# Will this change to a Trainium2 kernel pass its check?

The kernel runs 3 model parts in a row (sana, mpt1b, qwenmoe) on the 8 cores of one Trainium2 chip. It is written with Tile and Bass and kept as a source tree under src/, which a build step joins into one file. The check builds it, runs it in the instruction-level simulator with the race detector on, and compares the outputs with a reference. The source before the change passes.

## The change

~~~diff
--- a/src/schedule.py
+++ b/src/schedule.py
@@ -56,9 +56,9 @@
         self.part = down.parts(e, m, 2, h, [[s.soften], [s.weigh], [s.mix, lambda: mpt1b.last(self, 1, here)], []])
         self.y2.send(q.y2_all[:], q.y2[:], [oproj.output(e, c, q, s.here)])
         self.y1[0].finish()
-        self.y2.finish()
     def fourth(self):
         mpt1b.last(self, 2, self.part)
+        self.y2.finish()
         self.y1[1].finish()
         self.e.exchange.finish()
 def store_y0(tc, k, out):
@@ -94,11 +94,11 @@
         tc.no_sync_barrier()
         store_y0(tc, k, outs[0])
         tc.no_sync_barrier()
-        y1 = lambda t: q.dma_start(out=outs[1][128 * t:128 * t + 128, :].rearrange("p (r n) -> p r n", r=8), in_=k.m.y1_all[t][:])
+        y1 = lambda q, t: q.dma_start(out=outs[1][128 * t:128 * t + 128, :].rearrange("p (r n) -> p r n", r=8), in_=k.m.y1_all[t][:])
         section(tc, k, "third", k.third)
-        y1(0), y1(1)
-        q.dma_start(out=outs[2][:, :].rearrange("p (r n) -> p r n", r=8), in_=k.q.y2_all[:])
+        y1(q, 0), y1(q, 1)
         tc.no_sync_barrier()
         section(tc, k, "fourth", k.fourth)
-        y1(2)
+        y1(tc.nc.scalar, 2)
+        q.dma_start(out=outs[2][:, :].rearrange("p (r n) -> p r n", r=8), in_=k.q.y2_all[:])
 
~~~

## Review

The change moves y2.finish from third to fourth and moves the outs[2] store to the end, with the y1(2) store issued on the scalar engine. What do the stages in src/schedule.py look like before the change?

~~~text
$ cat -n src/schedule.py | sed -n '1,80p'
1	from contextlib import ExitStack
2	from src.common.arena import Shelf
3	from src.common.consts import Consts
4	from src.common.env import Env
5	from src.common.gains import Gains
6	from src.common.outputs import Home, Spread
7	from src.mpt1b import down, order as mpt1b, prepare as mprep, up
8	from src.mpt1b.plan import Plan as MptPlan
9	from src.qwenmoe import oproj, order as qwenmoe, prepare as qprep, tokens
10	from src.qwenmoe.plan import Plan as QwenPlan
11	from src.sana import order as sana, prepare
12	from src.sana.loads import Slices
13	from src.sana.plan import Plan as SanaPlan
14	FIRST = ("sana_g_a", "sana_b_a")
15	MORE = ("sana_g_m", "sana_b_m", "mpt1b_g_a", "mpt1b_g_m", "qwenmoe_g_a")
16	class Stack:
17	    ROOTS = "natural_log_exp_and_others"
18	    def __init__(self, tc, es, ins):
19	        self.ins, self.e = ins, Env(tc, es)
20	        self.shelf = Shelf(self.e.arena, "S")
21	        self.y0, self.y2 = Home(self.e, "y0", [128, 4 * 280]), Spread(self.e, "y2")
22	        self.y1 = [Spread(self.e, f"y1_{i}") for i in range(2)]
23	    def start(self):
24	        e, ins = self.e, self.ins
25	        e.nc.scalar.preload_act_table_set(self.ROOTS)
26	        self.c = Consts(e, self.shelf)
27	        self.gains, self.more = (Gains(e, self.shelf, n, [(v, ins[v]) for v in vs], l) for n, vs, l in (("gains", FIRST, 0), ("more_gains", MORE, 6)))
28	        p = self.p = SanaPlan(e, self.shelf)
29	        self.m, self.q = MptPlan(e, self.shelf, p.mine), QwenPlan(e)
30	        self.q.ident16 = self.c.ident[0:16, 0:16]
31	        prepare.first_loads(e, p, ins, self.gains)
32	        prepare.late_loads(e, p, ins)
33	        e.stream.wait(e.nc.gpsimd, "s_v")
34	        self.more.load(e, p.more_rows, p.more_ends, "pool")
35	        here = Slices(e.nc, e.nc.gpsimd)
36	        mprep.small_loads(e, self.m, ins, here)
37	        prepare.small_loads(e, p, ins, here)
38	        mprep.load_attention(e, self.m, ins)
39	        prepare.clear(e, p)
40	        mprep.start(e, self.m)
41	    def first(self):
42	        self.x2 = mpt1b.attention(self, sana.tail(self, sana.attention(self)))
43	    def second(self):
44	        y = mpt1b.mlp_tiles(self, *self.x2)
45	        self.tokens = tokens.handed_over(self.e, self.c, self.q, self.m.y1, y)
46	        mpt1b.home(self, 0, y)
47	        self.y0.finish()
48	    def third(self):
49	        e, c, m, q = self.e, self.c, self.m, self.q
50	        qprep.load_values(e, q, self.ins, [])
51	        qprep.load_out(e, q, self.ins, [])
52	        e.nc.scalar.preload_act_table_set(self.ROOTS)
53	        s, h = qwenmoe.Steps(self, self.tokens), up.turned(e, c, m, 1, self.H[1])
54	        here = down.parts(e, m, 1, h, [[], [s.project], [], [s.query, s.score]])
55	        h = up.turned(e, c, m, 2, self.H[2])
56	        self.part = down.parts(e, m, 2, h, [[s.soften], [s.weigh], [s.mix, lambda: mpt1b.last(self, 1, here)], []])
57	        self.y2.send(q.y2_all[:], q.y2[:], [oproj.output(e, c, q, s.here)])
58	        self.y1[0].finish()
59	        self.y2.finish()
60	    def fourth(self):
61	        mpt1b.last(self, 2, self.part)
62	        self.y1[1].finish()
63	        self.e.exchange.finish()
64	def store_y0(tc, k, out):
65	    y0, q = out[:, :].rearrange("(t p) d -> p t d", p=128), tc.nc.sync
66	    with tc.If(q.partition_id() == 0):
67	        for r in range(8):
68	            part = k.y0.buf[r - 1, :, :].rearrange("p (t n) -> p t n", t=4) if r else k.p.y0[:]
69	            q.dma_start(out=y0[:, :, 256 * r:256 * r + 256], in_=part[:, :, 0:256])
70	            q.dma_start(out=y0[:, :, 2048 + 24 * r:2072 + 24 * r], in_=part[:, :, 256:280])
71	def section(tc, k, name, body):
72	    nc, done, end, loads = tc.nc, {}, tc.alloc_semaphore(f"end_{name}"), tc.alloc_semaphore(f"loads_{name}")
73	    with tc.tile_critical(name=name, done=done):
74	        block = nc.cur_bb.bb
75	        first = len(block.instructions)
76	        body()
77	        touched = {True: set(), False: set()}
78	        for i in block.instructions[first:]:
79	            touched[i.engine == nc.sync.engine] |= {a.bass_ap.tensor.name for a in (*i.ins, *i.outs) if getattr(a, "bass_ap", None) is not None}
80	        for engine in (nc.tensor, nc.scalar, nc.vector):
~~~

The first 80 lines show y2.send on line 57 followed by y1[0].finish and y2.finish, and section opening at line 71 without its end. What does the rest of section do with done, end and loads, and how does the kernel order the stores?

~~~text
$ cat -n src/schedule.py | sed -n '71,125p'
71	def section(tc, k, name, body):
72	    nc, done, end, loads = tc.nc, {}, tc.alloc_semaphore(f"end_{name}"), tc.alloc_semaphore(f"loads_{name}")
73	    with tc.tile_critical(name=name, done=done):
74	        block = nc.cur_bb.bb
75	        first = len(block.instructions)
76	        body()
77	        touched = {True: set(), False: set()}
78	        for i in block.instructions[first:]:
79	            touched[i.engine == nc.sync.engine] |= {a.bass_ap.tensor.name for a in (*i.ins, *i.outs) if getattr(a, "bass_ap", None) is not None}
80	        for engine in (nc.tensor, nc.scalar, nc.vector):
81	            engine.drain().then_inc(end, 1)
82	        nc.gpsimd.nop().then_inc(end, 1)
83	        nc.sync.drain().then_inc(loads, 1)
84	        done[end, 4] = k.e.memory(touched[False])
85	        done[loads, 1] = k.e.memory(touched[True] - touched[False])
86	def run(tc, ins, outs):
87	    q = tc.nc.sync
88	    with ExitStack() as es:
89	        k = Stack(tc, es, ins)
90	        with tc.tile_critical(name="first", no_gpsimd_drain=True):
91	            k.start()
92	            k.first()
93	        section(tc, k, "second", k.second)
94	        tc.no_sync_barrier()
95	        store_y0(tc, k, outs[0])
96	        tc.no_sync_barrier()
97	        y1 = lambda t: q.dma_start(out=outs[1][128 * t:128 * t + 128, :].rearrange("p (r n) -> p r n", r=8), in_=k.m.y1_all[t][:])
98	        section(tc, k, "third", k.third)
99	        y1(0), y1(1)
100	        q.dma_start(out=outs[2][:, :].rearrange("p (r n) -> p r n", r=8), in_=k.q.y2_all[:])
101	        tc.no_sync_barrier()
102	        section(tc, k, "fourth", k.fourth)
103	        y1(2)
~~~

The first 80 lines show Spread and Home imported from src/common/outputs.py and finish called on both, with no bodies there. What do send and finish wait on, which engine do they use, and what do they clear?

~~~text
$ cat -n src/common/outputs.py | sed -n '1,80p'
1	from concourse.replica_groups import get_cc_xor_peer_info
2	from src.common.consts import BF
3	from src.common.ticks import Tick, wait
4	ENGINES = 8
5	def few(mask):
6	    bits = [i for i in range(16) if mask >> i & 1][:ENGINES]
7	    assert len(bits) == ENGINES
8	    return sum(1 << i for i in bits)
9	class Home:
10	    def __init__(self, e, name, shape):
11	        self.e, self.buf = e, e.nc.dram_tensor(f"{name}_all", [7, *shape], BF)
12	        e.others.append(self.buf)
13	        self.sent, self.arrive = Tick(e.tc, f"{name}_sent"), Tick(e.tc, f"{name}_here", fresh=True)
14	    def send(self, src, ready):
15	        g = self.e.nc.gpsimd
16	        wait(g, *ready)
17	        for arm in g.switch_core_id(n=128):
18	            r = arm.logical % 8
19	            if r:
20	                peer = get_cc_xor_peer_info(arm.logical, r)
21	                g.remote_dma(self.buf[r - 1, :, :], src, self.arrive.sem, self.sent.sem, peer.peer_pid, peer.peer_routing_id, few(peer.peer_dma_mask))
22	                g.sem_inc(self.arrive.sem, 7 * ENGINES)
23	            else:
24	                g.sem_inc(self.sent.sem, ENGINES)
25	        self.sent.n += ENGINES
26	        self.arrive.n += 7 * ENGINES
27	    def finish(self):
28	        g = self.e.nc.gpsimd
29	        wait(g, self.arrive.at(), self.sent.at())
30	        g.clobber_nop([g.lower_ap(self.buf[:, :, :])])
31	class Spread:
32	    def __init__(self, e, name):
33	        self.e, self.buffers = e, []
34	        self.sent, self.arrive = Tick(e.tc, f"{name}_sent"), Tick(e.tc, f"{name}_here", fresh=True)
35	    def send(self, dst, src, ready):
36	        g = self.e.nc.gpsimd
37	        wait(g, *ready)
38	        op = g.remote_dma_broadcast_einops(dst, src, remote_sem=self.arrive.sem, local_sem=self.sent.sem, repeat="R p n -> S p R n")
39	        self.arrive.n += op.ins.remote_sem_inc()
40	        self.sent.n += g.remote_dma_broadcast_local_sem_inc
41	        self.buffers.append(dst)
42	    def finish(self):
43	        g = self.e.nc.gpsimd
44	        wait(g, self.arrive.at(), self.sent.at())
45	        g.clobber_nop([g.lower_ap(b) for b in self.buffers])
~~~

Spread.finish waits on gpsimd for arrive and sent, then puts a clobber_nop over the buffers (outputs.py 42-45); section maps end and loads to touched memory (lines 79-85). Hazards: y2 or y2_all bytes reused by the fourth section, a lost wait before the store, scalar queue order. Where does mpt1b.last write and send?

~~~text
$ cat -n src/mpt1b/order.py | sed -n '1,80p'
1	from src.mpt1b import columns, down, mix, oproj, prepare, qkv, scores, up
2	from src.qwenmoe import prepare as qprep
3	def attention(k, x):
4	    e, c, m = k.e, k.c, k.m
5	    Gm = prepare.make_G(e, m, k.more, "mpt1b_g_m", [m.G_read])
6	    prepare.load_out(e, m, k.ins, [e.pe.at()])
7	    load = lambda i: prepare.load_down(e, m, k.ins, i, [*k.free_sana, e.pe.at()])
8	    QK, T, S, X, here, M, C, x2 = {}, {}, {}, {}, {}, {}, {}, {}
9	    def scored(t):
10	        T[t] = qkv.turned(e, c, m, t, QK[t])
11	        S[t] = [scores.scores(e, m, t, h, [T[t], k.alibi]) for h in range(2)]
12	    def mixed(t):
13	        X[t] = [scores.turned(e, c, m, t, h, S[t][h]) for h in range(2)]
14	        here[t] = mix.mixed(e, c, m, t, X[t])
15	    M[0] = columns.merged(e, c, m, 0, x[0])
16	    for t in range(3):
17	        QK[t] = qkv.queries_keys(e, c, m, t, x[t], k.gw_qkv, M[t], [lambda: scored(t - 1)] if t else [])
18	        if t:
19	            load(2 * t - 2), load(2 * t - 1)
20	        if t < 2:
21	            M[t + 1] = columns.merged(e, c, m, t + 1, x[t + 1])
22	        qkv.values(e, m, t, M[t], [lambda: mixed(t - 1)] if t else [])
23	    scored(2)
24	    def residual(t, *calls):
25	        y = oproj.residual(e, m, t, k.p.y0[:, t + 1, 0:256], here[t], calls)
26	        C[t] = columns.centred(e, m, 3 + t, m.x2[:, t, :], y)
27	    send = lambda t: x2.__setitem__(t, columns.send(e, c, m, 3 + t, m.x2T[t], C[t]))
28	    residual(0)
29	    mixed(2)
30	    send(0)
31	    residual(1)
32	    k.gw_up = prepare.fold(e, m, "up", [Gm])
33	    residual(2, lambda: send(1))
34	    return x2, send
35	def mlp_tiles(k, x2, send):
36	    e, c, m, q, gw = k.e, k.c, k.m, k.q, k.gw_up
37	    for i in range(4, 8):
38	        prepare.load_down(e, m, k.ins, i, [])
39	    k.H, k.keys = [], []
40	    def hidden(t, *calls):
41	        e.nc.scalar.preload_act_table_set(k.ROOTS)
42	        k.H.append(up.hidden(e, c, m, t, x2[t], gw, columns.merged(e, c, m, 3 + t, x2[t]), calls))
43	    hidden(0, lambda: send(2))
44	    qprep.load_query(e, q, k.ins, [])
45	    for i in range(4):
46	        qprep.load_keys(e, q, k.ins, i, [])
47	    qprep.load_weights(e, q, k.ins, [])
48	    hidden(1)
49	    keys = lambda *parts: [k.keys.append(qprep.turn_keys(e, c, q, i)) for i in parts]
50	    part = down.parts(e, m, 0, up.turned(e, c, m, 0, k.H[0]), [[], [lambda: keys(0, 1)], [lambda: keys(2, 3)], [lambda: keys(4, 5)]])
51	    hidden(2, lambda: keys(6, 7))
52	    k.read = [e.pe.at()]
53	    return down.summed(e, c, m, 0, part)
54	def home(k, t, y):
55	    k.y1[t // 2].send(k.m.y1_all[t][:], k.m.y1[:, t, :], [y])
56	def last(k, t, here):
57	    home(k, t, down.summed(k.e, k.c, k.m, t, here))
~~~

The outs[2] store reads k.q.y2_all, which QwenPlan in src/qwenmoe/plan.py places. At which arena offsets do y2 and y2_all lie?

~~~text
$ cat -n src/qwenmoe/plan.py | sed -n '1,80p'
1	from src.common.arena import Shelf
2	from src.common.consts import BF, F32, P
3	from src.qwenmoe.config import B, COLS, KT, PAIRS, S
4	class Plan:
5	    def __init__(self, e):
6	        a = e.arena
7	        self.keys = a.place("qkeys", "W", 0, [P, PAIRS, 2, P], BF, 4, 6)
8	        self.w_q = a.place("qw_q", "W", 16384, [P, KT, COLS], BF, 4, 6)
9	        self.w_kv = a.place("qw_kv", "M", 0, [P, KT, 2, COLS], BF, 4, 6)
10	        self.vals = a.place("qvals", "M", 16384, [P, PAIRS, 2, P], BF, 4, 6)
11	        self.w_o = a.place("qw_o", "D", 0, [P, KT, COLS], BF, 4, 6)
12	        s = Shelf(a, "W", 28160)
13	        self.b3 = s.put("qb3", [B, 3 * COLS], BF, 4, 6)
14	        self.cs = s.put("qcs", [B, 2, 64], BF, 4, 6)
15	        s = Shelf(a, "D", 16384)
16	        self.qkv = s.put("qqkv", [B, 3 * COLS], F32, 4, 6)
17	        self.mine = s.put("qmine", [P, 2, B], BF, 4, 6)
18	        self.xT = s.put("qxT", [P, KT, B], BF, 4, 6)
19	        self.mixT = s.put("qmixT", [P, KT, B], BF, 4, 6)
20	        s = Shelf(a, "D", 53504)
21	        self.rot = s.put("qrot", [B, 4, 2, 64], F32, 4, 6)
22	        self.sin = s.put("qsin", [B, 4, 2, 64], F32, 4, 6)
23	        s = Shelf(a, "D", 20736)
24	        self.xg = s.put("qxg", [P, KT, B], BF, 6, 6)
25	        self.sq = s.put("qsq", [P, KT, B], BF, 6, 6)
26	        self.sc = s.put("qsc", [B, 2, S + 1], F32, 6, 6)
27	        self.st = s.put("qst", [P, 2, 2, B], F32, 6, 6)
28	        self.pT = s.put("qpT", [P, 2, 2, B], BF, 6, 6)
29	        self.qb = s.put("qqb", [B, 2, P], BF, 6, 6)
30	        self.qT = s.put("qqT", [P, 2, B], BF, 6, 6)
31	        self.red = s.put("qred", [B, 16], F32, 6, 6)
32	        self.p = s.put("qp", [B, 2, S + 1], F32, 6, 6)
33	        self.pb = s.put("qpb", [B, 2, S + 2], BF, 6, 6)
34	        self.vn = s.put("qvn", [B, 2, P], BF, 6, 6)
35	        self.dg = s.put("qdg", [B, 2, B], BF, 6, 6)
36	        self.y2 = s.put("qy2", [B, COLS], BF, 6, 6)
37	        self.mix = s.put("qmix", [P, 2, B], BF, 6, 6)
38	        self.y2_all = a.place("y2_all", "XT", 4608 * 6, [B, 8, COLS], BF, 6, 6)
~~~

Line 84 of schedule.py calls k.e.memory on the touched names, and fourth ends with self.e.exchange.finish. How does Env.memory turn names into regions for the done map, and which set of tensors does it add?

~~~text
$ cat -n src/common/env.py | sed -n '1,80p'
1	from src.common.arena import Arena
2	from src.common.banks import Bank, Ring
3	from src.common.exchange import Exchange
4	from src.common.stream import Stream
5	from src.common.ticks import Tick
6	class Env:
7	    def __init__(self, tc, es):
8	        self.tc, self.nc = tc, tc.nc
9	        self.pe, self.act, self.dve, self.pool = (Tick(tc, f"t_{x}") for x in ("pe", "act", "dve", "pool"))
10	        self.arena = Arena(self.nc, es)
11	        banks = self.banks = [Bank(self.nc, es, i) for i in range(8)]
12	        self.acc = Ring(banks[0:4])
13	        self.turns = Ring(banks[4:6])
14	        self.side = Ring(banks[6:8])
15	        self.wide = Ring(banks[4:8])
16	        self.others = []
17	        self.stream = Stream(tc)
18	        self.exchange = Exchange(tc)
19	    def memory(self, names):
20	        return [t[:] for t in (*self.arena.made, *(b.t for b in self.banks), *self.others) if t.name in names]
~~~

y2 sits on shelf D from 20736 and y2_all at XT 27648 (4608 times 6), both phase 6 to 6 (plan.py 23-38); memory filters named tensors (env.py 19-20). Which tensors and banks does down.summed write?

~~~text
$ cat -n src/mpt1b/down.py | sed -n '1,80p'
1	from src.common.consts import ALU
2	from src.common.ticks import wait
3	from src.mpt1b.config import COLS, HT
4	def parts(e, m, t, ready, between=((),) * 4):
5	    nc, pe = e.nc, e.nc.tensor
6	    e.stream.wait(pe, *m.down_loads)
7	    part, marks = m.part[t % 2], []
8	    wait(pe, ready)
9	    slot = e.exchange.slot()
10	    for n in range(4):
11	        for call in between[n]:
12	            call()
13	        bank = e.acc.take(pe)
14	        for k in range(HT):
15	            last = pe.matmul(bank.f32, m.hidT[t % 2][:, k, :], m.w_down[:, k, 512 * n:512 * n + 512], start=k == 0, stop=k == HT - 1)
16	        mark = e.pe.mark(last)
17	        eng, tick, copy = (nc.scalar, e.act, nc.scalar.copy) if n % 2 else (nc.vector, e.dve, nc.vector.tensor_copy)
18	        wait(eng, (e.pe, mark), m.part_free[t % 2])
19	        k = tick.mark(copy(part[:, 512 * n:512 * n + 512], bank.f32))
20	        bank.free = ((tick, k),)
21	        marks.append((tick, k))
22	    m.hidT_free[t % 2] = (e.pe, mark)
23	    here = e.exchange.send(f"part{t}", [(m.got[t][:], part[:], "rearrange", "R p (S n) -> S p R n")], slot, marks[2:])
24	    m.part_free[t % 2] = e.exchange.sent[slot].at()
25	    return here
26	def summed(e, c, m, t, arrived):
27	    nc, pe, v = e.nc, e.nc.tensor, e.nc.vector
28	    wait(pe, arrived)
29	    bank = e.acc.take(pe)
30	    out = bank.f32[:, 0:COLS]
31	    for r in range(8):
32	        last = pe.matmul(out, c.ident[:], m.got[t][:, r, :], start=r == 0, stop=r == 7)
33	    wait(v, (e.pe, e.pe.mark(last)))
34	    k = e.dve.mark(v.tensor_tensor(out=m.y1[:, t, :], in0=out, in1=m.x2[:, t, :], op=ALU.add))
35	    bank.free = ((e.dve, k),)
36	    return e.dve, k
~~~

Exchange comes from src/common/exchange.py and its finish ends fourth (schedule.py line 63), now after y2.finish. What does exchange.finish wait for, and on which engine?

~~~text
$ cat -n src/common/exchange.py | sed -n '1,80p'
1	from src.common.ticks import Tick, wait
2	class Exchange:
3	    def __init__(self, tc, slots=4):
4	        self.tc, self.g = tc, tc.nc.gpsimd
5	        self.sent = [Tick(tc, f"sent{i}") for i in range(slots)]
6	        self.turn = 0
7	    def slot(self, *engines):
8	        i = self.turn % len(self.sent)
9	        self.turn += 1
10	        for eng in engines:
11	            wait(eng, self.sent[i].at())
12	        return i
13	    def send(self, name, parts, slot, ready):
14	        arrive = Tick(self.tc, f"arrive_{name}", fresh=True)
15	        wait(self.g, *ready)
16	        for dst, src, how, pattern in parts:
17	            op = self.g.remote_dma_broadcast_einops(dst, src, remote_sem=arrive.sem, local_sem=self.sent[slot].sem, **{how: pattern})
18	            arrive.n += op.ins.remote_sem_inc()
19	            self.sent[slot].n += self.g.remote_dma_broadcast_local_sem_inc
20	        return arrive.at()
21	    def finish(self):
22	        for tick in self.sent:
23	            wait(self.g, tick.at())
~~~

m.y1, m.y1_all and the m.got and m.x2 that down.summed reads belong to MptPlan in src/mpt1b/plan.py. At which arena places do they lie relative to y2 and y2_all, and until which phase do they live?

~~~text
$ cat -n src/mpt1b/plan.py | sed -n '1,80p'
1	from src.common.arena import Shelf
2	from src.common.consts import BF, F32, P
3	from src.mpt1b.config import COLS, D, HIDDEN, HT, KT, T, TILES
4	LAST = (3, 3, 3, 4, 4, 5)
5	class Plan:
6	    def __init__(self, e, small, mine):
7	        a, self.mine = e.arena, mine
8	        self.w_qkv = a.place("mw_qkv", "M", 0, [P, KT, 3 * COLS], BF, 0, 3)
9	        self.w_o = a.place("mw_o", "M", 24576, [P, KT, COLS], BF, 0, 3)
10	        self.w_up = a.place("mw_up", "D", 20736, [P, KT, HIDDEN], BF, 1, 5)
11	        self.w_down = a.place("mw_down", "E", 0, [P, HT, D], BF, 3, 6)
12	        self.xT = [a.place(f"mxT{t}", "XT", 4608 * (5 + t), [P, KT, P], BF, 3, 3) for t in range(TILES)]
13	        self.x2T = [a.place(f"mx2T{t}", "XT", 4608 * (5 + t), [P, KT, P], BF, 4, 4 + t // 2) for t in range(TILES)]
14	        self.mixT = [a.place(f"mmixT{t}", "XT", 4608 * (1 + t), [P, KT, P], BF, 3, 3 + t // 2) for t in range(TILES)]
15	        self.got = [a.place(f"mgot{t}", "XT", 4608 * (1 + t), [P, 8, COLS], BF, 4 + t // 2, 5 + t) for t in range(TILES)]
16	        self.y1_all = [a.place(f"y1_all{t}", "XT", 4608 * i, [P, 8, COLS], BF, 5 + t, 6 + t // 2) for t, i in enumerate((5, 1, 7))]
17	        self.part = [a.place(f"mpart{i}", "XT", 4608 * 4 * i, [P, D], BF, 4, 6) for i in range(2)]
18	        s, end = Shelf(a, "D", 8192), Shelf(a, "D", 53504)
19	        self.qkN = [s.put(f"mqkN{i}", [P, 2 * COLS], BF, 3, 3) for i in range(2)]
20	        self.vN = s.put("mvN", [P, TILES, COLS], BF, 3, 3)
21	        self.qkT = s.put("mqkT", [P, 4, T], BF, 3, 3)
22	        self.s = [s.put(f"ms{h}", [P, T], F32, 3, 3) for h in range(2)]
23	        self.p = [s.put(f"mp{h}", [P, T], BF, 3, 3) for h in range(2)]
24	        self.bias = end.put("mbias", [P, 2, T], F32, 1, 3)
25	        self.pT = [x.put(f"mpT{h}", [P, T], BF, 3, 3) for h, x in enumerate((s, end))]
26	        self.gap, self.hide = (a.place(f"m{n}", "D", 8192 + at, [P, w], F32, 1, 1) for n, at, w in (("gap", 0, T), ("hide", 1536, P)))
27	        s = Shelf(a, "D", 8192)
28	        self.hid = [s.put(f"mhid{i}", [P, HIDDEN], BF, 4, 6) for i in range(2)]
29	        self.hidT = [s.put(f"mhidT{i}", [P, HT, P], BF, 4, 6) for i in range(2)]
30	        s = small
31	        self.x2 = s.put("mx2", [P, TILES, COLS], F32, 3, 7)
32	        self.y1 = s.put("my1", [P, TILES, COLS], BF, 5, 7)
33	        self.xc = [s.put(f"mxc{i}", [P, COLS], BF, 2, 3 + i) for i in range(2)]
34	        self.own = s.put("mown", [P, 2, COLS], BF, 0, 4)
35	        self.slope_bf = s.put("mslope_bf", [P, 2], BF, 0, 2)
36	        self.slope = s.put("mslope", [P, 4], F32, 0, 2)
37	        self.stat = [s.put(f"mstat{i}", [P, 8], F32, 2, 3 + i // 5) for i in range(2 * TILES)]
38	        self.stats = [s.put(f"mstats{i}", [P, 8, 8], F32, 2, LAST[i]) for i in range(2 * TILES)]
39	        self.tmp = [s.put(f"mtmp{i}", [P, 8], F32, 2, LAST[i]) for i in range(2 * TILES)]
40	        self.red = [s.put(f"mred{h}", [P, 8], F32, 3, 3) for h in range(2)]
41	        self.md = [s.put(f"mmd{i}", [P, P], BF, 0, 4 + i // 2) for i in range(TILES)]
42	        self.rows = [s.put(f"mrows{i}", [P, P], BF, 2, LAST[i]) for i in range(2 * TILES)]
43	        self.G = s.put("mG", [P, 17, 32], BF, 0, 3)
44	        s = Shelf(a, "W", 24576)
45	        self.gw_qkv = s.put("mgw_qkv", [P, 3 * COLS], BF, 3, 3)
46	        self.gw_up = s.put("mgw_up", [P, HIDDEN], BF, 3, 5)
~~~

Memory: region XT slot 6 holds y2_all, and the phase 7 placements in plan.py 12-46 are got2 slot 3, y1_all2 slot 7, x2 and y1. Which pages under docs describe tile_critical, done and clobber_nop?

~~~text
$ grep -rnE 'tile_critical|clobber_nop|done=|done\[' docs
(library or docs, not printed)
~~~

The grep pointed to 02-tile.md lines 118 to 180 for the done map, drains, clobber_nop and a numbered list of pitfalls. Does a section's entry wait per done tensor, and what does the y2 transfer left in flight at the end of third risk?

~~~text
$ cat -n docs/trainium-docs/programming-models/02-tile.md | sed -n '116,186p'
(library or docs, not printed)
~~~

02-tile.md 118-180 showed that with done=, later code depending on what the body does with a listed tile waits for that tile's value, that the drains stay if a hand-placed tensor is missing from done=, and that Tile has no rule of its own for a GpSimd DMA still open when a later REBASE resets the remote-DMA rings. Yet in src part2's sent tick (down.py 23-24) is waited for by exchange.finish after the y1 send. The y1[1] send in fourth now precedes y2.finish, so reads of slot 7's earlier holder mx2T2 have to be ordered without it, through part2 or through the y1[0].finish that stays in third. Which engine reads x2T in up.hidden, and how are its marks waited for?

~~~text
$ cat -n src/mpt1b/up.py | sed -n '1,60p'
1	from src.common.consts import ACT
2	from src.common.project import project
3	from src.common.ticks import wait
4	from src.common.turn import turn
5	from src.mpt1b.columns import rows
6	from src.mpt1b.config import HT, ROWS, TILES
7	def hidden(e, c, m, t, arrived, gw, marks, meanwhile=()):
8	    nc, pe, s, r = e.nc, e.nc.tensor, e.nc.scalar, []
9	    i = TILES + t
10	    e.stream.wait(pe, *m.up_loads)
11	    wait(pe, arrived)
12	    for half in range(2):
13	        lo = 512 * half
14	        bank = e.acc.take(pe)
15	        def closing():
16	            wait(pe, gw, r[0])
17	            return [(m.rows[i][:], m.gw_up[:, lo:lo + 512])]
18	        last = project(pe, bank.f32, lambda k: m.x2T[t][:, k, :], lambda k: m.w_up[:, k, lo:lo + 512], ROWS, closing,
19	                       meanwhile if half else [lambda: r.append(rows(e, c, m, i, marks))])
20	        wait(s, (e.pe, e.pe.mark(last)), marks[1], m.hid_free[t % 2])
21	        k = e.act.mark(s.activation(out=m.hid[t % 2][:, lo:lo + 512], in_=bank.f32, func=ACT.Gelu_apprx_tanh, scale=m.tmp[i][:, 3:4]))
22	        bank.free = ((e.act, k),)
23	    return e.act, k
24	def turned(e, c, m, t, ready):
25	    hid = m.hid[t % 2]
26	    bank, mark = turn(e, c, [(hid[:, 128 * j:128 * j + 128], 128) for j in range(HT)], [ready])
27	    m.hid_free[t % 2] = mark
28	    v = e.nc.vector
29	    wait(v, mark, m.hidT_free[t % 2])
30	    k = e.dve.mark(v.tensor_copy(m.hidT[t % 2][:].rearrange("p j t -> p (j t)"), bank.bf16))
31	    bank.free = ((e.dve, k),)
32	    return e.dve, k
~~~

up.py 11-21 reads x2T on PE, and down.py 14-23 sends a part after PE marks reach scalar and vector copies. Section lines 78-84 likely list y2_all under end_fourth; for a write in the body that no operand shows, the docs (02-tile.md, item 3) have clobber_nop name it beforehand on the same engine. clobber_nop's emitted form was not shown. Does the changed kernel pass?

## Verdict

1. The change moves y2.finish behind the last(2) send in fourth, stores y2_all after fourth, and issues the y1_all[2] store on scalar.
2. Lost wait: Spread.finish (outputs.py 42-45) waits on gpsimd for arrive and sent, then names y2_all in clobber_nop. gpsimd's nop then increments end_fourth, and done[end, 4] (schedule.py 80-84) makes the sync store wait. That rests on clobber_nop leaving an operand with bass_ap, which was not seen directly.
3. Bytes: y2_all holds XT slot 6 (src/qwenmoe/plan.py 38). The phase 7 XT tenants in src/mpt1b/plan.py are got2 in slot 3 and y1_all2 in slot 7; fourth writes y1 and y1_all2 (down.py 34, order.py 55). This hazard is closed.
4. Slot 7 reuse: y1_all2 replaces mx2T2, read on PE in up.py 18; summed waits for part2 (down.py 28), sent after PE marks and copies. y2.finish is not needed. This hazard is closed.
5. Descriptor rings: y2 stays open over the y1 send, but part2's sent tick does too in the passing source, until exchange.finish, so a REBASE there is unlikely.
6. Scalar queue: the store stands behind scalar's end_fourth increment; gpsimd does not wait for it, so no cycle was found. The weightiest risk is step 2, and it likely holds.

Forecast: passes.

## The check

~~~text
tile_stack_sana_mpt1b_qwenmoe.py: 49 modules, 1532 lines
Relative error of output 0 in the simulator: 2.710e-03
Relative error of output 1 in the simulator: 4.012e-03
Relative error of output 2 in the simulator: 4.808e-03
1 passed
~~~

## What the pass rests on

The changed kernel passed, the largest of the three printed relative errors being 4.808e-03, and the output showed no reason. The least proven link is clobber_nop in the fourth section. Does the kernel fail when both y2 waits stay in fourth on gpsimd and just the declared write of y2_all goes?

In fourth, y2.finish ends with clobber_nop over y2_all, which puts y2_all in the touched set and under end_fourth, so the last sync store waits for gpsimd's arrival waits. Without it the waits still run on gpsimd, but the store of outs[2] is likely tied to end_third alone, which gpsimd reaches without waiting for y2. The store should then read y2_all while peers' transfers are still in flight, finding bytes of mx2T1 from XT slot 6 or racing with the arrivals.

~~~diff
--- a/src/schedule.py
+++ b/src/schedule.py
@@ -58,7 +58,8 @@
         self.y1[0].finish()
     def fourth(self):
         mpt1b.last(self, 2, self.part)
-        self.y2.finish()
+        for tick in (self.y2.arrive, self.y2.sent):
+            self.e.nc.gpsimd.wait_ge(tick.sem, tick.n)
         self.y1[1].finish()
         self.e.exchange.finish()
 def store_y0(tc, k, out):
~~~

The build should be accepted and the run should fail on the outs[2] store's read of y2_all, likely as a bad read conflicting with mx2T1, or otherwise as a RaceCondition on y2_all.

~~~text
tile_stack_sana_mpt1b_qwenmoe.py: 49 modules, 1533 lines
E   concourse.bass_interp.WorkerRaceCondition: Worker process crashed during simulation: 4 (exit code 1), 5 (exit code 1), 8 (exit code 1)
E   Worker 4 raised bass_rust.RaceCondition: Multi-core race on timed_kernel/y2_all_299: prior op issued by core 3, current op issued by core 3 (detected on core 3)
E   READ(timed_kernel/y2_all_299) without proper synchronization with prior op WRITE(timed_kernel/y2_all_299) that updates y2_here to 2, but this READ only waited on y2_here >= 0. The current op is SDMA packets on HWDGE queue of SP (qSPDynamicHW) engines 0,1,2,3,4,5,6,7,8,9,10,11,12,13,14,15 (#75 on engine 0).
E   Prior Instruction I-3662 :  PL RemoteDMABroadcastHostgenTriggerAnt wait:S[t_dve]>=231 out=[dt.bfloat16@timed_kernel/y2_all_299_set:[[2048, 16], [1, 2048]]] in=[dt.bfloat16@timed_kernel/qy2_297_set:[[256, 16], [1, 256]]] contiguous_bytes=512 remote_sem=124 remote_sem_name=y2_here local_sem_update=SyncUpdate(sync_type='semaphore', id=123, ant_name='y2_sent', update_mode='sem-add-imm', update_value=16, update_reg=None) src_stride_d=0 src_stride_i=262144 src_stride_j=0 dst_stride_s=512 dst_stride_i=262144 dst_stride_j=0 dim_i=16 dim_j=1 dst_shared=False cce=0 cce_dtype=0 replica_group_size=8 port_peer_only=False  layer=timed_kernel
E   Current Instruction I-3709 :  SP DMACopy wait:S[DMAHW2_88]>=32 out=[dt.bfloat16@out_2_set:[[2048, 16], [1, 2048]]] in=[dt.bfloat16@timed_kernel/y2_all_299_set:[[2048, 16], [1, 2048]]] queue=qSPDynamicHW mode=Copy oob_is_err=True cce_op=AluOpType.bypass single_packet=False ant_dge_precooked=True  update:S[DMAHW2_88]+=16 layer=timed_kernel
E   Prior WRITE AP: PhysicalAccessPattern(ap=[[2048, 16], [1, 256]], offset=768, dtype=dt.bfloat16, dynamic_ap_info=None, memref='timed_kernel/y2_all_299', memsetref='timed_kernel/y2_all_299_set', shape_register=None, bass_ap=None)
E   Current READ AP: PhysicalAccessPattern(ap=[[2048, 16], [1, 2048]], offset=0, dtype=dt.bfloat16, dynamic_ap_info=None, memref='timed_kernel/y2_all_299', memsetref='timed_kernel/y2_all_299_set', shape_register=None, bass_ap=None)
E   Shadow view of prior WRITE:1967
E   Shadow view of current READ:1972
E   Prior Instruction Traceback:
E     File "test_sim_stack_sana_mpt1b_qwenmoe.py", line 1161, in test_tile_stack_sana_mpt1b_qwenmoe
E       _rtest()
E     File "test_sim_stack_sana_mpt1b_qwenmoe.py", line 867, in test_tile_stack_sana_mpt1b_qwenmoe
E       _ret = tile_stack_sana_mpt1b_qwenmoe_kernel(tc, ins, outs)
E     File "src/main.py:11, in tile_stack_sana_mpt1b_qwenmoe_kernel
E       schedule__run(tc, ins, outs)
E     File "src/schedule.py:99, in schedule__run
E       schedule__section(tc, k, "third", k.third)
E     File "src/schedule.py:77, in schedule__section
E       body()
E     File "src/schedule.py:57, in third
E       self.y2.send(q.y2_all[:], q.y2[:], [qwenmoe_oproj__output(e, c, q, s.here)])
E     File "src/common/outputs.py:38, in send
E       op = g.remote_dma_broadcast_einops(dst, src, remote_sem=self.arrive.sem, local_sem=self.sent.sem, repeat="R p n -> S p R n")
E     File "concourse/bass.py", line 830, in remote_dma_broadcast_einops
E   Current Instruction Traceback:
E     File "test_sim_stack_sana_mpt1b_qwenmoe.py", line 1161, in test_tile_stack_sana_mpt1b_qwenmoe
E       _rtest()
E     File "test_sim_stack_sana_mpt1b_qwenmoe.py", line 867, in test_tile_stack_sana_mpt1b_qwenmoe
E       _ret = tile_stack_sana_mpt1b_qwenmoe_kernel(tc, ins, outs)
E     File "src/main.py:11, in tile_stack_sana_mpt1b_qwenmoe_kernel
E       schedule__run(tc, ins, outs)
E     File "src/schedule.py:104, in schedule__run
E       q.dma_start(out=outs[2][:, :].rearrange("p (r n) -> p r n", r=8), in_=k.q.y2_all[:])
E   caused by RuntimeError: in instruction I-3709: OpDebugInfo(OpDebugInfoData { op_name: None, tensorizer_id: None, filename: Some("tile_stack_sana_mpt1b_qwenmoe.py"), lineno: Some(1521), bass_funcname: Some("schedule__run"), kernel_name: Some("test_tile_stack_sana_mpt1b_qwenmoe:timed_kernel"), 
E   (The other workers' errors are in this exception's `raised`, and on stderr.)
1 failed
~~~

## Why

In the changed src/schedule.py, y2.finish runs in fourth: gpsimd waits there for y2_here and y2_sent, then clobber_nop names y2_all. section puts the memory touched by engines other than sync under end_fourth, which gpsimd increments after those waits; the outs[2] store is traced behind the section. This version passed. The break kept both waits in fourth and dropped the clobber_nop for y2_all; worker 4 reported a RaceCondition on y2_all, the store having waited only on y2_here >= 0. No run prints the list under end_fourth or varies the scalar store alone, so neither is isolated.

In both passing versions, y2's waits and the clobber_nop naming y2_all stood in one section traced ahead of the outs[2] store; with the waits in fourth and no clobber_nop naming y2_all there, the store raced.

Read before the verdict: src/schedule.py:1-80, src/schedule.py:71-125, src/common/outputs.py:1-80, src/mpt1b/order.py:1-80, src/qwenmoe/plan.py:1-80, src/common/env.py:1-80, src/mpt1b/down.py:1-80, src/common/exchange.py:1-80, src/mpt1b/plan.py:1-80, docs/trainium-docs/programming-models/02-tile.md:116-186, src/mpt1b/up.py:1-60.
